# Will this change to a Trainium2 kernel pass its check?

The kernel runs 3 model parts in a row (gptneo, yuan, nllbd) on the 8 cores of one Trainium2 chip. It is written with Tile and Bass and kept as a source tree under src/, which a build step joins into one file. The check builds it, runs it in the instruction-level simulator with the race detector on, and compares the outputs with a reference. The source before the change passes.

## The change

~~~diff
--- a/src/gptneo/weights.py
+++ b/src/gptneo/weights.py
@@ -1,18 +1,16 @@
 from src.common.kinds import P
 from src.gptneo.config import KD, KU, UP_PIECE
-def load_up(env, place, side):
+def load_up(env, place):
     src, chunks, loads = env.ins["gptneo_w_up"].rearrange("(k p) f -> p k f", p=P), [], []
     for k in range(KD // UP_PIECE):
         tile = place(f"up{k}")
         loads.append((tile, [(tile[:], src[:, k * UP_PIECE : (k + 1) * UP_PIECE, :])]))
         chunks += [tile[:, i, :] for i in range(UP_PIECE)]
-    env.stream.together(loads, side)
+    env.stream.together(loads)
     return chunks
-def load_down(env, place):
-    src, chunks = env.ins["gptneo_w_down"].rearrange("(c p) d -> p c d", p=P), []
-    for c in range(KU):
-        tile = place(f"down{c}")
-        env.stream.load(tile, (tile[:], src[:, c, :]))
-        chunks.append(tile)
+def load_down(env, place, side):
+    src = env.ins["gptneo_w_down"].rearrange("(c p) d -> p c d", p=P)
+    chunks = [place(f"down{c}") for c in range(KU)]
+    env.stream.together([(tile, [(tile[:], src[:, c, :])]) for c, tile in enumerate(chunks)], side)
     return chunks
 
--- a/src/schedule.py
+++ b/src/schedule.py
@@ -41,7 +41,7 @@
         second.add(f"nllbd_g_{block}", f"nllbd_b_{block}", *(f"nllbd_{b}" for b in BIASES[block]))
     second.add("nllbd_b_ck", "nllbd_b_cv", "nllbd_b_o", "nllbd_b_co", "nllbd_b_down")
     first.load()
-    ups, downs = neo_weights.load_up(env, neo, second.as_load()), neo_weights.load_down(env, neo)
+    ups, downs = neo_weights.load_up(env, neo), neo_weights.load_down(env, neo, second.as_load())
     qkv = yuan_weights.load_qkv(env, yuan)
     env.consts, env.warm = Consts(env), Warm(env)
     pid = nc.gpsimd.partition_id()
@@ -58,7 +58,7 @@
     trig = rope.angles(env, yuan, second)
     output_bias = weights.residual_biases(env, nllbd, second)
     yuan_project.fold_gain(env, second, qkv, 0, 16)
-    env.warm.spin(36)
+    env.warm.spin(84)
     small = yuan("small")
     by_head, turned = [], 0
     def turn(n):
@@ -165,12 +165,12 @@
     small, arrived = project.scale(env, nllbd, gath, "m")
     base = hand.base(env, nllbd, x[:], output_bias["m"], "m")
     late = yuan_hand.scatter(env, yuan, rest, 1)
-    first = yuan_hand.output(env, yuan, yuan_gath)
     wait_for(env.tc, neo_hand.store(env, whole).ins, arrived, "out_0 leaves the DMA engines to the exchange")
     held = project.scaled(env, nllbd, out, small, "m")
     hidT = hidden.turn(env, nllbd, held, bias)
     part = hand.project(env, nllbd, "m", lambda n: [(hidT[:, c, :], tiles["down"][:, c, n * 512 : (n + 1) * 512]) for c in range(4)])
     got = hand.scatter(env, nllbd, part, "m")
+    first = yuan_hand.output(env, yuan, yuan_gath)
     yuan_hand.settle(env, late, own, mine, 1)
     rest = yuan_hand.gather_rest(env, yuan, mine)
     yuan_hand.store(env, first, rest)
~~~

## Review

The diff moves the side argument of stream.together from load_up to load_down in src/gptneo/weights.py. This look greps for the definition of together, its callers and the side load, starting from the names together and as_load in the diff. Where are they defined, and who else uses them?

~~~text
$ grep -rnE 'together|as_load|class Stream|\.stream\b' src
src/gptneo/weights.py:9:    env.stream.together(loads, side)
src/gptneo/weights.py:15:        env.stream.load(tile, (tile[:], src[:, c, :]))
src/nllbd/weights.py:29:        env.stream.load(tiles[name], *((cut(tiles[name]), src) for cut, src in sources[name]))
src/schedule.py:7:from src.common.stream import Stream
src/schedule.py:29:        env.stream, env.exchange = Stream(env), Exchange(env)
src/schedule.py:36:    env.stream.load(x, (x[:], env.ins["gptneo_x"][:, :]))
src/schedule.py:44:    ups, downs = neo_weights.load_up(env, neo, second.as_load()), neo_weights.load_down(env, neo)
src/schedule.py:124:    env.stream.hold(arrived)
src/schedule.py:146:    env.stream.hold(arrived)
src/common/stream.py:3:class Stream:
src/common/stream.py:9:        self.together([(tile, pieces)], run=run)
src/common/stream.py:13:    def together(self, loads, side=None, run=None):
src/common/vectors.py:21:        self.env.stream.together([self.as_load()])
src/common/vectors.py:22:    def as_load(self):
src/yuan/weights.py:10:        env.stream.load(tile, *pieces)
src/yuan/weights.py:15:    return env.stream.load(tile, (tile[:], env.ins["yuan_w_o"].rearrange("(h p) d -> p h d", h=HEADS)))
src/yuan/weights.py:20:    return env.stream.load(tile, (tile[:], src), run=SHORT if g < PASSING else None)
src/yuan/weights.py:25:    return env.stream.load(tile, (tile[:].rearrange("p q j e -> p q (j e)"), src))
~~~

The grep showed together defined at src/common/stream.py:13, called from weights.py:9, stream.py:9 and vectors.py:21. This look reads the whole of src/common/stream.py, following that line. Which queue, semaphore and wait does together use, and what does side add to the order?

~~~text
$ cat -n src/common/stream.py | sed -n '1,60p'
1	from src.common.order import wait_for
2	RING = 12
3	class Stream:
4	    def __init__(self, env):
5	        self.env = env
6	        self.sems = [env.tc.alloc_semaphore(f"stream{i}") for i in range(RING)]
7	        self.loads, self.gate = 0, None
8	    def load(self, tile, *pieces, run=None):
9	        self.together([(tile, pieces)], run=run)
10	        return tile
11	    def hold(self, instruction):
12	        self.gate = instruction
13	    def together(self, loads, side=None, run=None):
14	        tc, nc = self.env.tc, self.env.nc
15	        small = list(side[1]) if side else []
16	        share = -(-len(small) // len(loads))
17	        done, queue = {}, []
18	        for tile, pieces in [*loads, *([side] if side else [])]:
19	            sem = self.sems[self.loads % RING]
20	            self.loads += 1
21	            done[(sem, 16 * len(pieces))] = [tile]
22	            queue.append((sem, pieces))
23	        with tc.tile_critical(name=f"stream{self.loads}", done=done):
24	            if self.gate is not None:
25	                wait_for(tc, tc.active_crit_inst, self.gate, "the stream leaves the DMA engines to the exchange")
26	                self.gate = None
27	            for sem, pieces in queue[: len(loads)]:
28	                for out, src in pieces:
29	                    nc.sync.dma_start(out=out, in_=src, max_dma_last_dim=run).then_inc(sem, 16)
30	                for out, src in small[:share]:
31	                    nc.sync.dma_start(out=out, in_=src).then_inc(queue[-1][0], 16)
32	                small = small[share:]
~~~

Lines 18-22 of stream.py give each load one of RING = 12 semaphores in turn, and the key of done is the pair of semaphore and 16 times the pieces. The side's pieces are spread by share at line 16. If one group holds more than 12 entries, keys could repeat. What are KD, KU and UP_PIECE, imported at weights.py line 2 from the config?

~~~text
$ cat -n src/gptneo/config.py | sed -n '1,40p'
1	from src.common.kinds import CORES, P
2	D = 2048
3	UNITS = 8192 // CORES
4	KD = D // P
5	KU = UNITS // P
6	HALVES = 2
7	OWN = HALVES * P
8	EPS = 1e-5
9	C8 = ("core_a", "core_b", "hbm")
10	SHARDS = {
11	    "gptneo_w_up": (None, C8),
12	    "gptneo_b_up": (C8,),
13	    "gptneo_w_down": (C8, None),
14	}
15	UP_PIECE = 2
16	DOWN_PIECE = 1
~~~

The stream source showed the ring of 12 semaphores and side's share per load. The diff's first schedule hunk lies at src/schedule.py line 44. What loads come before and after it, and what are first and second made of?

~~~text
$ cat -n src/schedule.py | sed -n '24,84p'
24	from src.yuan.plan import PLAN as YUAN
25	ALL = {ENGINE.SP, ENGINE.PE, ENGINE.Activation, ENGINE.DVE, ENGINE.Pool}
26	def run(tc, ins, outs):
27	    with tc.sbuf_pool(name="arena", bufs=1) as sbuf, tc.psum_pool(name="banks", bufs=1) as psum:
28	        env = Env(tc, ins, outs, Arena(sbuf, psum))
29	        env.stream, env.exchange = Stream(env), Exchange(env)
30	        with tc.manual_schedule(engines=ALL):
31	            layers(env)
32	def layers(env):
33	    nc = env.nc
34	    neo, yuan, nllbd = (Placer(env.arena, name, plan) for name, plan in (("neo", NEO), ("yuan", YUAN), ("nllbd", NLLBD)))
35	    x = neo("x")
36	    env.stream.load(x, (x[:], env.ins["gptneo_x"][:, :]))
37	    first, second = Table(env, "first", 0, 5), Table(env, "second", 1024, 5)
38	    first.add("gptneo_g_m", "gptneo_b_m", "gptneo_b_up")
39	    second.add("gptneo_b_down", "yuan_g_a", "yuan_cos", "yuan_sin")
40	    for block in COLUMNS:
41	        second.add(f"nllbd_g_{block}", f"nllbd_b_{block}", *(f"nllbd_{b}" for b in BIASES[block]))
42	    second.add("nllbd_b_ck", "nllbd_b_cv", "nllbd_b_o", "nllbd_b_co", "nllbd_b_down")
43	    first.load()
44	    ups, downs = neo_weights.load_up(env, neo, second.as_load()), neo_weights.load_down(env, neo)
45	    qkv = yuan_weights.load_qkv(env, yuan)
46	    env.consts, env.warm = Consts(env), Warm(env)
47	    pid = nc.gpsimd.partition_id()
48	    xn = neo_norm.scales(env, neo, x)
49	    first.turn(halves=False)
50	    hT = neo_norm.turn(env, neo, first, xn)
51	    env.consts.later(env)
52	    hidT = neo_up.run(env, neo, first, hT, ups)
53	    stages = [yuan_weights.load_keys(env, yuan, g) for g in range(STAGES)]
54	    part = neo_down.run(env, neo, hidT, downs)
55	    got = neo_hand.scatter(env, neo, part)
56	    second.turn()
57	    parts = neo_hand.own_parts(env, neo, x, second, pid)
58	    trig = rope.angles(env, yuan, second)
59	    output_bias = weights.residual_biases(env, nllbd, second)
60	    yuan_project.fold_gain(env, second, qkv, 0, 16)
61	    env.warm.spin(36)
62	    small = yuan("small")
63	    by_head, turned = [], 0
64	    def turn(n):
65	        nonlocal turned
66	        for _ in range(n):
67	            h = turned // (KEY_PIECES // HEADS)
68	            if h == len(by_head):
69	                by_head.append(yuan(f"keys{h}"))
70	            keys.turn(env, by_head[h], stages[turned], turned)
71	            turned += 1
72	            if len(stages) < KEY_PIECES:
73	                stages.append(yuan_weights.load_keys(env, yuan, len(stages)))
74	    own, gath = neo_hand.settle(env, neo, got, second, parts)
75	    turn(9)
76	    banks = yuan_project.banks(env)
77	    rstd = yuan_project.scale(env, gath, small)
78	    yuan_project.blocks(env, banks, gath, qkv, 0, 16)
79	    turn(2)
80	    held = rope.tiles(yuan)
81	    q = rope.rotate(env, held, banks[0], rstd, trig, 0)
82	    v_new = yuan_project.new_values(env, yuan, banks[1], rstd)
83	    turn(3)
84	    qT = rope.turn_queries(env, yuan, q)
~~~

KU = 8 and KD / UP_PIECE = 16 / 2 = 8, so each group has 8 loads, and the one that takes the side has 9 entries, below RING = 12; no key repeats. Open hazards: ring semaphore reuse, placement of the down tiles and second, spin(84), and the moved output call. What do the lines around src/schedule.py hunk 168 hold, and what follows?

~~~text
$ cat -n src/schedule.py | sed -n '118,197p'
118	    raw = attend.banks(env, "a", P)
119	    attend.masks(env, raw, env.consts.mask[:])
120	    out = project.product(env, gath, mid, "a", (0, 1, 4))
121	    small, arrived = project.scale(env, nllbd, gath, "a")
122	    rest = part
123	    base = hand.base(env, nllbd, mine[:, 0, :], output_bias["a"], "a")
124	    env.stream.hold(arrived)
125	    weights.load(env, nllbd, tiles, "mem", "wck", "wcv", "w_c")
126	    held = project.scaled(env, nllbd, out, small, "a")
127	    qT = attend.turn(env, nllbd, "qT_a", held[:, 0, :], bias[:, 0:1], 5, "dve")
128	    kT = attend.turn(env, nllbd, "kT_a", held[:, 1, :], bias[:, 1:2], 6, "act")
129	    attend.scores(env, raw, qT, kT, masked=True)
130	    p = attend.soft(env, nllbd, raw, small, "a")
131	    env.warm.spin(8)
132	    mixT = attend.mixed(env, nllbd, p, [held[:, 2, :]], bias[:, 2:3], "a")
133	    part = hand.project(env, nllbd, "a", lambda n: [(mixT[:], tiles["wo"][:, n * 512 : (n + 1) * 512])])
134	    got = hand.scatter(env, nllbd, part, "a")
135	    memT = nllbd("memT")
136	    for i in range(SB):
137	        memory.turn(env, nllbd, tiles, i, memT)
138	    mid = center.gains(env, nllbd, second, tiles, "c")
139	    x, gath = hand.settle(env, nllbd, got, base, "a")
140	    mean, bias = fold("c", mid)
141	    center.subtract(env, mid, mean)
142	    kcT = memory.keys(env, nllbd, tiles, memT, second.col("nllbd_b_ck"))
143	    out = project.product(env, gath, mid, "c", (0,))
144	    small, arrived = project.scale(env, nllbd, gath, "c")
145	    base = hand.base(env, nllbd, x[:], output_bias["c"], "c")
146	    env.stream.hold(arrived)
147	    weights.load(env, nllbd, tiles, "wco", "w_m", "down")
148	    held = project.scaled(env, nllbd, out, small, "c")
149	    qT = attend.turn(env, nllbd, "qT_c", held[:, 0, :], bias[:, 0:1], 4, "dve")
150	    raw = attend.banks(env, "c", SB * P)
151	    attend.scores(env, raw, qT, kcT)
152	    p = attend.soft(env, nllbd, raw, small, "c")
153	    vc = memory.values(env, nllbd, tiles, memT)
154	    mixT = attend.mixed(env, nllbd, p, [vc[:, i, :] for i in range(SB)], second.col("nllbd_b_cv"), "c")
155	    part = hand.project(env, nllbd, "c", lambda n: [(mixT[:], tiles["wco"][:, n * 512 : (n + 1) * 512])])
156	    got = hand.scatter(env, nllbd, part, "c")
157	    mid = center.gains(env, nllbd, second, tiles, "m")
158	    mean = center.means(env, nllbd, mid, "m")
159	    env.warm.spin(6)
160	    x, gath = hand.settle(env, nllbd, got, base, "c")
161	    bias = center.biases(env, nllbd, second, tiles, "m")
162	    center.subtract(env, mid, mean)
163	    env.warm.spin(14)
164	    out = project.product(env, gath, mid, "m", (0, 1))
165	    small, arrived = project.scale(env, nllbd, gath, "m")
166	    base = hand.base(env, nllbd, x[:], output_bias["m"], "m")
167	    late = yuan_hand.scatter(env, yuan, rest, 1)
168	    first = yuan_hand.output(env, yuan, yuan_gath)
169	    wait_for(env.tc, neo_hand.store(env, whole).ins, arrived, "out_0 leaves the DMA engines to the exchange")
170	    held = project.scaled(env, nllbd, out, small, "m")
171	    hidT = hidden.turn(env, nllbd, held, bias)
172	    part = hand.project(env, nllbd, "m", lambda n: [(hidT[:, c, :], tiles["down"][:, c, n * 512 : (n + 1) * 512]) for c in range(4)])
173	    got = hand.scatter(env, nllbd, part, "m")
174	    yuan_hand.settle(env, late, own, mine, 1)
175	    rest = yuan_hand.gather_rest(env, yuan, mine)
176	    yuan_hand.store(env, first, rest)
177	    env.warm.spin(10)
178	    hand.finish(env, nllbd, got, base)
~~~

Those lines show line 168 output(env, yuan, yuan_gath) moving below line 173 and still above settle at 174, with scatter of late at 167 unmoved. The call names yuan_hand, likely src/yuan/hand.py. Which tiles, engine and queue do output, scatter, settle and store use there?

~~~text
$ cat -n src/yuan/hand.py | sed -n '1,70p'
1	from src.common import evac
2	from src.common.handoff import columns_sum, rows_sum, stream_block
3	from src.common.kinds import BF16, CORES, P
4	from src.common.norms import block_stats
5	from src.yuan.config import HEADS
6	def project(env, place, mixT, wo, half):
7	    nc = env.nc
8	    part = place(f"part{half}")
9	    for n in range(2):
10	        y = env.arena.bank(f"yuan_y{half}{n}", n, [P, 4, P])
11	        for h in range(HEADS):
12	            at = (half * 2 + n) * 512
13	            nc.tensor.matmul(y[:], lhsT=mixT[:, h, :], rhs=wo[:, h, at : at + 512], start=h == 0, stop=h == HEADS - 1)
14	        evac.copy(nc, "act" if n else "dve", part[:, n * 4 : (n + 1) * 4, :], y[:])
15	    return part
16	def scatter(env, place, part, half):
17	    got = place(f"got{half}")
18	    env.exchange.scatter(got[:], part[:])
19	    return got
20	def settle(env, got, residual, own, half):
21	    total = env.arena.bank(f"yuan_total{half}", 2, [P, P])
22	    rows_sum(env, total[:], got, [(env.consts.eye[:], residual[:, half, :])])
23	    evac.copy(env.nc, "dve", own[:, half, :], total[:])
24	def announce(env, place, got, residual, own):
25	    msg, gath = place("msg"), place("gath")
26	    block_stats(env.nc, msg[:, 64:70], own[:, 0, :])
27	    turned = env.arena.bank("yuan_own_turned", 3, [P, P])
28	    columns_sum(env, turned[:], got, [(residual[:, 0, :], env.consts.eye[:])])
29	    evac.copy(env.nc, "act", msg[:, 0:64].bitcast(BF16), turned[:])
30	    env.exchange.gather(gath[:], msg[:])
31	    return gath
32	def gather_rest(env, place, own):
33	    rest = place("rest")
34	    env.exchange.gather(rest[:], own[:, 1, :])
35	    return rest
36	def output(env, place, gath):
37	    out = place("first")
38	    turned = env.arena.bank("yuan_out", 7, [P, CORES, P], BF16)
39	    for r in range(CORES):
40	        env.nc.tensor.transpose(turned[:, r, :], stream_block(gath, r), env.consts.eye[:])
41	    evac.copy(env.nc, "act", out[:], turned[:])
42	    return out
43	def store(env, first, rest):
44	    dst = env.outs[1].rearrange("t (h r n) -> t h r n", h=2, n=P)
45	    env.nc.sync.dma_start(out=dst[:, 0], in_=first[:])
46	    env.nc.sync.dma_start(out=dst[:, 1], in_=rest[:])
~~~

output (hand.py 36-42) places first, takes bank 7, transposes gath blocks and copies by act. The move opens two hazards: gath may share bytes with a tile placed between lines 168 and 173, and bank 7 may still be live. src/schedule.py line 24 imports the yuan plan. Where do first and gath lie there?

~~~text
$ cat -n src/yuan/plan.py | sed -n '1,60p'
1	from src.common.arena import KB
2	from src.common.kinds import BF16, CORES, FP32, P
3	from src.yuan.config import BLOCKS, E, HE, HEADS, KD, KEY_PIECES, PAST, PIECE, PIECES, POSITIONS, QKV_PIECE, QUADS, RUN, STAGES
4	PLAN = {
5	    "cos": ([P, 64], FP32, "const", 2368),
6	    "sin": ([P, 64], FP32, "const", 2624),
7	    "nsin": ([P, 64], FP32, "const", 2880),
8	    "wo": ([P, HEADS, 2048], BF16, "wo", 0),
9	    "rot_a": ([P, 4, E], FP32, "act", 0),
10	    "rot_b": ([P, 4, E], FP32, "act", 2 * KB),
11	    "qk": ([P, 4, E], BF16, "act", 4 * KB),
12	    "v_new": ([P, HEADS, E], BF16, "act", 5 * KB),
13	    "qT": ([P, P, HEADS], BF16, "act", 5 * KB + 512),
14	    "scores": ([P, HEADS, P], FP32, "act", 6 * KB),
15	    "p": ([P, HEADS, PAST], BF16, "act", 7 * KB),
16	    "pz": ([P, QUADS, RUN, BLOCKS], BF16, "act", 8 * KB + 512),
17	    "diag": ([P, HEADS, P], BF16, "act", 10 * KB + 512),
18	    "mixT": ([P, HEADS, P], BF16, "act", 11 * KB),
19	    "small": ([P, 32], FP32, "act", 11 * KB + 512),
20	    "scratch": ([P, E], FP32, "act", 2 * KB),
21	    "part0": ([P, CORES, P], BF16, "act", 12 * KB),
22	    "part1": ([P, CORES, P], BF16, "act", 14 * KB),
23	    "got0": ([P, CORES, P], BF16, "act", 16 * KB),
24	    "got1": ([P, CORES, P], BF16, "act", 18 * KB),
25	    "first": ([P, CORES, P], BF16, "act", 20 * KB),
26	    "rest": ([P, CORES, P], BF16, "act", 22 * KB),
27	    "own": ([P, 2, P], BF16, "act", 35 * KB + 512),
28	    "msg": ([P, 70], FP32, "act", 36 * KB),
29	    "gath": ([P, CORES, 70], FP32, "act", 36 * KB + 320),
30	}
31	for i in range(KD // QKV_PIECE):
32	    PLAN[f"qkv{i}"] = ([P, QKV_PIECE, 3, HE], BF16, "qkv", i * QKV_PIECE * 3 * HE * 2)
33	for h in range(HEADS):
34	    PLAN[f"keys{h}"] = ([P, P, PAST], BF16, "keys", h * 32 * KB)
35	for g in range(KEY_PIECES):
36	    PLAN[f"stage{g}"] = ([P, POSITIONS, E], BF16, "big", 32 * KB + g % STAGES * 4 * KB)
37	for g in range(PIECES):
38	    PLAN[f"vals{g}"] = ([P, PIECE, RUN, E], BF16, "big", g * 4 * KB)
~~~

The yuan plan puts gath in act at 36 KB + 320 with 8 x 70 FP32, so 2240 bytes up to 38 KB + 512, and first at 20 KB of act for 2048 bytes. Whether nllbd tiles placed between lines 168 and 173 share those bytes is open, as is bank 7 from hand.py line 38. Which act tiles and banks does src/nllbd hold?

~~~text
$ grep -rnE '"act", [0-9(]|bank\(|KB' src/nllbd
src/nllbd/hand.py:14:        y = env.arena.bank(f"nllbd_y_{block}{n}", n, [P, 4, P])
src/nllbd/hand.py:27:    total = env.arena.bank(f"nllbd_total_{block}", 2, [P, P])
src/nllbd/hand.py:31:    turned = env.arena.bank(f"nllbd_own_{block}", 3, [P, P])
src/nllbd/hand.py:38:    total = env.arena.bank("nllbd_total_m", 2, [P, P])
src/nllbd/project.py:11:    outs = [env.arena.bank(f"nllbd_proj_{block}{i}", bank, [P, n]) for i, bank in enumerate(banks)]
src/nllbd/plan.py:1:from src.common.arena import KB
src/nllbd/plan.py:6:    "wo": ([P, D], BF16, "keys", 6 * KB),
src/nllbd/plan.py:7:    "w_c": ([P, KD, HE], BF16, "keys", 8 * KB),
src/nllbd/plan.py:8:    "wco": ([P, D], BF16, "keys", 10 * KB),
src/nllbd/plan.py:9:    "wck": ([P, KD, HE], BF16, "keys", 12 * KB),
src/nllbd/plan.py:10:    "wcv": ([P, KD, HE], BF16, "keys", 14 * KB),
src/nllbd/plan.py:11:    "w_m": ([P, KD, UNITS], BF16, "keys", 16 * KB),
src/nllbd/plan.py:12:    "down": ([P, KU, D], BF16, "keys", 24 * KB),
src/nllbd/plan.py:13:    "mem": ([P, SB, D], BF16, "keys", 32 * KB),
src/nllbd/plan.py:14:    "memT": ([P, KD, SOURCE], BF16, "keys", 38 * KB),
src/nllbd/plan.py:15:    "kcT": ([P, SOURCE], BF16, "keys", 44 * KB),
src/nllbd/plan.py:16:    "vc": ([P, SB, HE], BF16, "keys", 44 * KB + 768),
src/nllbd/plan.py:17:    "mid_a": ([P, KD, 3 * HE], BF16, "keys", 46 * KB),
src/nllbd/plan.py:18:    "mid_c": ([P, KD, HE], BF16, "keys", 52 * KB),
src/nllbd/plan.py:19:    "mid_m": ([P, KD, UNITS], BF16, "keys", 54 * KB),
src/nllbd/plan.py:20:    "res": ([P, 3, P], FP32, "vectors", 2 * KB),
src/nllbd/plan.py:21:    "proj_a": ([P, 3, HE], BF16, "act", 0),
src/nllbd/plan.py:22:    "proj_c": ([P, 1, HE], BF16, "act", 768),
src/nllbd/plan.py:23:    "proj_m": ([P, KU, P], BF16, "act", 1 * KB),
src/nllbd/plan.py:24:    "qT_a": ([P, P], BF16, "act", 2 * KB),
src/nllbd/plan.py:25:    "kT_a": ([P, P], BF16, "act", 2 * KB + 256),
src/nllbd/plan.py:26:    "qT_c": ([P, P], BF16, "act", 2 * KB + 512),
src/nllbd/plan.py:27:    "p_a": ([P, 2, P], BF16, "act", 4 * KB),
src/nllbd/plan.py:28:    "p_c": ([P, 2, SOURCE], BF16, "act", 4 * KB + 512),
src/nllbd/plan.py:29:    "pT_a": ([P, 2, P], BF16, "act", 6 * KB),
src/nllbd/plan.py:30:    "pT_c": ([P, 2 * SB, P], BF16, "act", 6 * KB + 512),
src/nllbd/plan.py:31:    "mixT_a": ([P, P], BF16, "act", 8 * KB),
src/nllbd/plan.py:32:    "mixT_c": ([P, P], BF16, "act", 8 * KB + 256),
src/nllbd/plan.py:33:    "hidT": ([P, KU, P], BF16, "act", 9 * KB),
src/nllbd/plan.py:34:    "last": ([P, P], BF16, "act", 10 * KB),
src/nllbd/plan.py:35:    "every": ([P, CORES, P], BF16, "qkv", 20 * KB),
src/nllbd/plan.py:43:    PLAN[f"x_{b}"] = ([P, P], FP32, "act", 26 * KB + 512 + i * 1024)
src/nllbd/plan.py:44:    PLAN[f"base_{b}"] = ([P, P], FP32, "act", 27 * KB + i * 1024)
src/nllbd/plan.py:45:    PLAN[f"base16_{b}"] = ([P, P], BF16, "act", 29 * KB + 512 + i * 256)
src/nllbd/plan.py:46:    PLAN[f"small_{b}"] = ([P, 16], FP32, "act", 30 * KB + 256 + i * 128)
(56 lines in all)
~~~

The printed nllbd lines put hidT at 9 KB and proj_m at 1 KB of act, clear of gath's 36 KB + 320; got and part of nllbd are not among those lines, and y, total and own use banks n, 2 and 3. The gptneo weights named down and up in the diff need their places. Do down tiles overlap up or each other in src/gptneo/plan.py?

~~~text
$ cat -n src/gptneo/plan.py | sed -n '1,40p'
1	from src.common.arena import KB
2	from src.common.kinds import BF16, CORES, FP32, P
3	from src.gptneo.config import D, KD, KU, OWN, UNITS, UP_PIECE
4	PLAN = {
5	    "x": ([P, D], BF16, "act", 0),
6	    "xn": ([P, D], BF16, "act", 4 * KB),
7	    "hT": ([P, KD, P], BF16, "act", 8 * KB),
8	    "hidT": ([P, KU, P], BF16, "act", 12 * KB),
9	    "part": ([P, CORES, OWN], BF16, "act", 14 * KB),
10	    "got": ([P, CORES, OWN], BF16, "act", 18 * KB),
11	    "xown": ([P, 2, P], BF16, "act", 22 * KB),
12	    "pick": ([P, 2], BF16, "act", 22 * KB + 512),
13	    "own": ([P, 2, P], BF16, "act", 24 * KB),
14	    "square": ([P, OWN], FP32, "act", 24 * KB + 512),
15	    "msg": ([P, 129], FP32, "act", 25 * KB + 512),
16	    "gath": ([P, CORES, 129], FP32, "act", 26 * KB + 512),
17	    "whole": ([P, 2, CORES, P], BF16, "act", 30 * KB + 640),
18	    "stats": ([P, 4, 6], FP32, "act", 34 * KB + 640),
19	    "mv": ([P, 2], FP32, "act", 34 * KB + 736),
20	    "rstd": ([P, 1], FP32, "act", 34 * KB + 768),
21	    "shift": ([P, 1], FP32, "act", 34 * KB + 800),
22	}
23	for k in range(KD // UP_PIECE):
24	    PLAN[f"up{k}"] = ([P, UP_PIECE, UNITS], BF16, "big", 32 * KB + k * UP_PIECE * UNITS * 2)
25	for c in range(KU):
26	    PLAN[f"down{c}"] = ([P, D], BF16, "big", c * D * 2)
~~~

The plan answers no: down tiles fill big from 0 to 8 x 2048 x 2 bytes = 32 KB and up tiles start at 32 KB. Still open are gath's neighbours in the unprinted nllbd plan lines, bank 7, the exchange's semaphores and where yuan_gath is made. Which lines decide these?

~~~text
$ grep -rnE 'bank\(.*, (7|bank|[a-z]+), \[|PLAN\[f"(gath|part|got|msg|own|send|\{)|alloc_semaphore|class (Exchange|Warm|Arena)|^RING|yuan_gath|hidden_?[a-z]*", [0-9]|hidT_m|, 7[,)]' src
src/gptneo/up.py:5:    banks = [env.arena.bank(f"neo_pre{i}", i, [P, 4, P], FP32) for i in range(2)]
src/nllbd/hand.py:14:        y = env.arena.bank(f"nllbd_y_{block}{n}", n, [P, 4, P])
src/nllbd/project.py:11:    outs = [env.arena.bank(f"nllbd_proj_{block}{i}", bank, [P, n]) for i, bank in enumerate(banks)]
src/nllbd/plan.py:39:    PLAN[f"part_{b}"] = ([P, CORES, P], BF16, "qkv", at)
src/nllbd/plan.py:40:    PLAN[f"got_{b}"] = ([P, CORES, P], BF16, "qkv", at + 2048)
src/nllbd/plan.py:41:    PLAN[f"gath_{b}"] = ([P, CORES, 70], FP32, "qkv", at + 4096)
src/nllbd/plan.py:42:    PLAN[f"msg_{b}"] = ([P, 70], FP32, "qkv", at + 6336)
src/nllbd/memory.py:18:    raw = env.arena.bank("nllbd_vc", 7, [P, SB, HE])
src/nllbd/attend.py:6:    turned = env.arena.bank(f"nllbd_{name}_turned", bank, [P, P], BF16)
src/nllbd/center.py:21:    raw = env.arena.bank(f"nllbd_bias_{block}", 7, [P, n])
src/schedule.py:115:    gath = yuan_gath = yuan_hand.announce(env, yuan, got, own, mine)
src/schedule.py:168:    first = yuan_hand.output(env, yuan, yuan_gath)
src/common/warm.py:3:class Warm:
src/common/warm.py:11:        out = self.env.arena.bank(f"warm{self.count}", bank, [P, WIDTH])
src/common/arena.py:23:class Arena:
src/common/stream.py:2:RING = 12
src/common/stream.py:6:        self.sems = [env.tc.alloc_semaphore(f"stream{i}") for i in range(RING)]
src/common/exchange.py:3:class Exchange:
src/yuan/hand.py:10:        y = env.arena.bank(f"yuan_y{half}{n}", n, [P, 4, P])
src/yuan/hand.py:38:    turned = env.arena.bank("yuan_out", 7, [P, CORES, P], BF16)
~~~

The grep put nllbd part, got, gath and msg in qkv, clear of act, made yuan_gath at schedule.py line 115, and showed bank 7 also in center.py line 21 and memory.py line 18. The moved output now follows a scatter of the Exchange class at src/common/exchange.py line 3. Which semaphores and which wait do these transfers use?

~~~text
$ cat -n src/common/exchange.py | sed -n '1,60p'
1	from src.common.kinds import CORES
2	EVERYONE = [list(range(CORES))]
3	class Exchange:
4	    def __init__(self, env):
5	        self.env, self.opened = env, 0
6	    def _send(self, dst, src, **pattern):
7	        tc = self.env.tc
8	        self.opened += 1
9	        with tc.collective(replica_groups=EVERYONE, shared_outs=[dst], sems=1, stream=self.opened) as cc:
10	            (arrived,) = cc.sems
11	            n = cc.remote_dma_broadcast_einops(dst, src, remote_sem=arrived, **pattern)
12	            cc.wait_inc(arrived, n, acquire=[dst])
13	    def scatter(self, dst, src):
14	        self._send(dst, src, rearrange="R p S f -> S p R f")
15	    def gather(self, dst, src):
16	        self._send(dst, src, repeat="R p f -> S p R f")
~~~

Each transfer opens a collective with one semaphore and a wait_inc that acquires dst, and schedule.py line 115 makes gath and yuan_gath one tile, and line 120 passes gath to a product, ahead of the moved call; how collectives recycle semaphores was not shown. The down group now reuses stream semaphores of x, first and up0 to up4. What do the docs say a tile_critical with done waits for on reuse?

~~~text
$ grep -rnE 'tile_critical|done=|`done`|reus.*semaphore|semaphore.*reus' docs
(library or docs, not printed)
~~~

By the docs page 02-tile.md, line 147, each section with done= counts its listed values anew when it is entered, which lets several sections use one semaphore; what a section waits for when it reuses one was not shown. hidden.turn's bank, warm.py's bank for spin(84), and collective semaphore recycling stay open. Does the changed kernel pass the check?

## Verdict

1. The change groups the down loads with the second table's side pieces in one section, loads the up tiles without the side, raises spin from 36 to 84, and moves yuan_hand.output below hand.scatter.
2. Ring: KU = 8 loads plus one side give 9 entries against RING = 12 (config.py 3-5, stream.py 2), so no key of done repeats. Seven of its nine semaphores were used by earlier sections; 02-tile.md line 147 says values count from the entry and sections may share one. Whether an entry wait covers reuse was not read; it is likely.
3. Memory: down fills 0 to 8 x 2048 x 2 bytes = 32 KB of big and up begins at 32 KB (gptneo/plan.py 23-26), so no down tile shares bytes with an up tile.
4. Moved output: gath stays at 36 KB + 320 of act (yuan/plan.py 29). hidT and proj_m lie at 9 KB and 1 KB of act, part and got in qkv (nllbd/plan.py 23, 33, 39-40). Its arrival is already needed at schedule.py 120.
5. Bank 7: center.py 21 takes it at schedule.py 161, before both positions. hidden.turn's bank was not read; a clash would likely only order the tiles.
6. spin(84) likely only delays PE; warm.py 11's bank was not traced.
7. The heaviest risk is semaphore reuse in step 2, and the documented counting makes it likely harmless. The kernel likely passes.

Forecast: passes.

## The check

~~~text
tile_stack_gptneo_yuan_nllbd.py: 41 modules, 1226 lines
Relative error of output 0 in the simulator: 2.730e-03
Relative error of output 1 in the simulator: 4.072e-03
Relative error of output 2 in the simulator: 7.039e-03
1 passed
~~~

## What the pass rests on

The check passed, with relative errors of 2.730e-03, 4.072e-03 and 7.039e-03, which answers the last question but not why. The earlier grep pointed to 02-tile.md lines 135-160 for done. Do these lines say what Tile does when two tiles of one section share a semaphore, as the nine down entries would with a smaller RING?

~~~text
$ cat -n docs/trainium-docs/programming-models/02-tile.md | sed -n '116,164p'
(library or docs, not printed)
~~~

The lines of 02-tile.md answer across sections: on a semaphore listed in done=, the core's own increments are held back until the count of the section before is complete. They name no such wait between two tiles inside one section. The side's pieces come from as_load at src/common/vectors.py line 22. How many pieces does it return, so that its key differs from a down tile's (semaphore, 16)?

~~~text
$ cat -n src/common/vectors.py | sed -n '1,50p'
1	from concourse import bass
2	from src.common.kinds import BF16, FP32, P
3	class Table:
4	    def __init__(self, env, name, offset, bank):
5	        self.env, self.name, self.bank = env, name, bank
6	        place = lambda what, dtype, at: env.arena.tile(f"{name}_{what}", [P, P], dtype, "vectors", offset + at)
7	        self.rows, self.cols, self.cols16 = place("rows", BF16, 0), place("cols", FP32, 256), place("cols16", BF16, 768)
8	        self.at, self.used, self.pieces = {}, 0, []
9	        env.nc.vector.memset(self.rows[:], 0.0)
10	    def add(self, *names):
11	        for name in names:
12	            source = self.env.ins[name]
13	            n, shape = source.shape[-1], source.shape
14	            flat = source[:] if len(shape) == 1 else source[0, :]
15	            rows, width = max(n // P, 1), min(n, P)
16	            self.at[name] = self.used
17	            self.pieces.append((self.rows[self.used : self.used + rows, :width], flat.rearrange("(k p) -> k p", p=width)))
18	            self.used += rows
19	        assert self.used <= P
20	    def load(self):
21	        self.env.stream.together([self.as_load()])
22	    def as_load(self):
23	        return self.rows, self.pieces
24	    def turn(self, halves=True):
25	        nc = self.env.nc
26	        turned = self.env.arena.bank(f"{self.name}_turned", self.bank, [P, P], BF16)
27	        nc.tensor.transpose(turned[:], self.rows[:], self.env.consts.eye[:])
28	        nc.vector.tensor_copy(out=self.cols[:], in_=turned[:])
29	        if halves:
30	            nc.vector.tensor_copy(out=self.cols16[:], in_=turned[:])
31	    def col(self, name, k=0, n=1):
32	        at = self.at[name] + k
33	        return self.cols[:, at : at + n]
34	    def col16(self, name, k=0, n=1):
35	        at = self.at[name] + k
36	        return self.cols16[:, at : at + n]
37	    def own_col(self, name, pid, first=0):
38	        return self.cols[:, bass.ds(pid + self.at[name] + first, 1)]
39	    def selector(self, name, k=0):
40	        at = self.at[name] + k
41	        return self.env.consts.eye[:, at : at + 1].to_broadcast([P, P])
42	    def spread(self, out, name, width=P, k=0, **flags):
43	        self.env.nc.tensor.matmul(out, lhsT=self.selector(name, k), rhs=self.rows[:, :width], start=True, stop=True, **flags)
~~~

vectors.py lines 17 and 22-23 show one piece per added name, and schedule.py lines 39 and 42 alone add nine names, so the side's key is at least (semaphore, 144) and differs from (semaphore, 16). This patch makes the ninth entry of the down group share down0's semaphore. Does the check report a semaphore race, another failure or a pass?

The safety rests most on each of the nine entries of the down section, eight down tiles and the second table, having its own semaphore from the ring of 12 in stream.py. The documentation orders increments between sections, but names no such order inside one. With a ring of 8 the side takes the semaphore of down0 under another count, and its pieces are issued between the down tiles. The reader of down0 then waits for a count of 16 that increments of down0 and of side pieces can reach together, so the kernel should likely fail with a semaphore race.

~~~diff
--- a/src/common/stream.py
+++ b/src/common/stream.py
@@ -1,5 +1,5 @@
 from src.common.order import wait_for
-RING = 12
+RING = 8
 class Stream:
     def __init__(self, env):
         self.env = env
~~~

The build likely passes, and the race detector likely stops the run with a SemaphoreRace on the stream semaphore shared by down0 and the second table's pieces.

~~~text
tile_stack_gptneo_yuan_nllbd.py: 41 modules, 1226 lines
E   AssertionError: tile_critical(done=...) (traced at src/common/stream.py:23): the body adds 336 to Sem103 (stream2), but done= lists 320
1 failed
~~~

## Why

In src/common/stream.py the down section has nine entries, eight down tiles and the second table's rows. RING = 12 gives each its own semaphore, so the body adds to each just what done= lists. The passing run agrees, and the RING = 8 run bears it out: down0 and the table shared stream2, where the body added 336 (16 and 320) against a listed 320. The runs do not isolate spin(84), the moved yuan_hand.output or semaphore reuse between sections.

The try slipped in expecting the build to pass and a SemaphoreRace to follow; instead an assertion on tile_critical(done=...), traced at stream.py:23, refused the section.

In these runs a nine-entry section held with one semaphore per entry, and was refused when two entries shared one and their sum exceeded the largest listed count.

Read before the verdict: src/common/stream.py:1-60, src/gptneo/config.py:1-40, src/schedule.py:24-84, src/schedule.py:118-197, src/yuan/hand.py:1-70, src/yuan/plan.py:1-60, src/gptneo/plan.py:1-40, src/common/exchange.py:1-60.
